# Will this change to a Trainium2 kernel pass its check?

The kernel runs 3 model parts in a row (switch, bloom560, glmedge) on the 8 cores of one Trainium2 chip. It is written with Tile and Bass and kept as a source tree under src/, which a build step joins into one file. The check builds it, runs it in the instruction-level simulator with the race detector on, and compares the outputs with a reference. The source before the change passes.

## The change

~~~diff
--- a/src/glmedge/mlp.py
+++ b/src/glmedge/mlp.py
@@ -66,7 +66,7 @@
         for m in range(FT):
             k.dve.wait(nc.tensor, hid[m // 4])
             last = nc.tensor.matmul(a.bank(BANKS[n]), a.hid3[:, m, :], a.wd3[:, m, 512 * n : 512 * n + 512], start=False, stop=m == FT - 1)
-        eng, c, copy = (nc.vector, k.dve, nc.vector.tensor_copy) if n % 2 else (nc.scalar, k.act, nc.scalar.copy)
+        eng, c, copy = (nc.scalar, k.act, nc.scalar.copy) if n % 2 else (nc.vector, k.dve, nc.vector.tensor_copy)
         pe.wait(eng, pe(last))
         c(copy((a.part3_1 if n // 2 else a.part3_0)[:, 512 * (n % 2) : 512 * (n % 2) + 512], a.bank(BANKS[n])))
         if n == 1:
@@ -78,7 +78,7 @@
     for n in range(2):
         cols, out = slice(512 * n, 512 * n + 512), a.bank(BANKS[2 * half + n])[0:16, :]
         tick = pe(nc.tensor.matmul(out, a.same16[:], parts[:, cols], start=True, stop=True))
-        eng, c, copy = (nc.vector, k.dve, nc.vector.tensor_copy) if n % 2 else (nc.scalar, k.act, nc.scalar.copy)
+        eng, c, copy = (nc.scalar, k.act, nc.scalar.copy) if n % 2 else (nc.vector, k.dve, nc.vector.tensor_copy)
         pe.wait(eng, tick)
         c(copy(y2[0:16, cols], out))
     return tick
--- a/src/switch/sections.py
+++ b/src/switch/sections.py
@@ -82,8 +82,9 @@
         queries = qkv.queries(k, 0, first_q, on_act=True)
         k.dve.wait(nc.vector, sides)
         own = qkv.own(k, 0, queries)
-        first_v = qkv.values(k, 0, qkv.project_v(k, 0, x, range(2, 4)), ones)
-        keys.append(qkv.keys(k, 1, second_k, on_act=False))
+        first_v = qkv.project_v(k, 0, x, range(2, 4))
+        keys.append(qkv.keys(k, 1, second_k, on_act=True))
+        first_v = qkv.values(k, 0, first_v, ones)
         for ticket in got_b:
             nc.vector.wait_ge(*ticket)
         k.pool.wait(nc.vector, zeros)
~~~

## Review

The diff swaps the engines of the copies in src/glmedge/mlp.py and moves keys and values in src/switch/sections.py. This look reads lines 1-80 of src/glmedge/mlp.py, up to inside the second hunk: which ticks do the functions return, and who waits for the copies?

~~~text
$ cat -n src/glmedge/mlp.py | sed -n '1,80p'
1	from src.common.arena import BF
2	from src.common.kernel import ACTF, ALU
3	from src.common.order import finished
4	from src.common.stream import landed
5	from src.glmedge.config import FT, KT
6	BANKS = (0, 1, 2, 7)
7	class Fold:
8	    def __init__(self, k, loaded):
9	        self.k, self.loaded, self.ticks = k, loaded, {}
10	        landed(k.nc.vector, *loaded["g"])
11	        self.gain = k.dve(k.nc.vector.tensor_copy(k.a.g3f[:], k.a.g3[:]))
12	    def multiply(self, name):
13	        k, s = self.k, self.k.nc.scalar
14	        k.dve.wait(s, self.gain)
15	        landed(s, self.loaded[name][0])
16	        w = k.a.w3g if name == "gate" else k.a.w3u
17	        self.ticks[name] = [k.act(s.activation(w[:, 0, t, :], w[:, 0, t, :], ACTF.Copy, scale=k.a.g3f[:, 0, t : t + 1])) for t in range(KT)]
18	    def add(self, name, tiles):
19	        k, v = self.k, self.k.nc.vector
20	        if 0 in tiles:
21	            landed(v, self.loaded[name][1])
22	        w = k.a.w3g if name == "gate" else k.a.w3u
23	        for t in tiles:
24	            k.act.wait(v, self.ticks[name][t])
25	            last = v.scalar_tensor_tensor(w[:, 0, t, :], w[:, 1, t, :], k.a.g3f[:, 1, t : t + 1], w[:, 0, t, :], op0=ALU.mult, op1=ALU.add)
26	        k.dve(last)
27	def turn(k):
28	    nc, a, act = k.nc, k.a, k.act
29	    ticks = []
30	    for half, bank in enumerate((5, 6)):
31	        out = a.bank(bank, dtype=BF)[:, 0:512]
32	        for t in range(4):
33	            last = nc.tensor.transpose(out[:, 128 * t : 128 * t + 128], a.x4n[:, 4 * half + t :: KT], a.ident[:])
34	        k.pe.wait(nc.scalar, k.pe(last))
35	        ticks.append(act(nc.scalar.copy(a.x4[:, 4 * half : 4 * half + 4, :], out.rearrange("p (k r) -> p k r", k=4))))
36	    return ticks
37	def gate_up(k, turned, touched):
38	    nc, a, pe, v, s, dve, act = k.nc, k.a, k.pe, k.nc.vector, k.nc.scalar, k.dve, k.act
39	    hid = a.hid3[:].rearrange("p m t -> p (m t)")
40	    ticks = []
41	    for i, w in enumerate((a.w3g, a.w3u)):
42	        for first, n in ((0, 4), (4, 2)):
43	            if first:
44	                k.dve.wait(nc.tensor, touched)
45	            for m in range(first, first + n):
46	                out = a.bank(3 + 2 * i + first // 4)[:, 128 * (m % 4) : 128 * (m % 4) + 128]
47	                for t in range(KT):
48	                    act.wait(nc.tensor, turned[i or t // 4])
49	                    last = nc.tensor.matmul(out, w[:, 0, t, 128 * m : 128 * m + 128], a.x4[:, t, :], start=t == 0, stop=t == KT - 1)
50	            tick = pe(last)
51	            pe.wait(v if i else s, tick)
52	            lo, hi = 128 * first, 128 * (first + n)
53	            if i == 0:
54	                gate = act(s.activation(a.gate3[:, lo:hi], a.bank(3 + first // 4)[:, 0 : hi - lo], ACTF.Silu))
55	            else:
56	                act.wait(v, gate)
57	                ticks.append(dve(v.tensor_tensor(hid[:, lo:hi], a.gate3[:, lo:hi], a.bank(5 + first // 4)[:, 0 : hi - lo], op=ALU.mult)))
58	    return ticks
59	def residual(k):
60	    a = k.a
61	    for n in range(4):
62	        k.nc.tensor.matmul(a.bank(BANKS[n]), a.own3[0:32, :], a.y1b[0:32, 512 * (n % 2) : 512 * (n % 2) + 512], start=True, stop=False)
63	def down(k, hid):
64	    nc, a, pe = k.nc, k.a, k.pe
65	    for n in range(4):
66	        for m in range(FT):
67	            k.dve.wait(nc.tensor, hid[m // 4])
68	            last = nc.tensor.matmul(a.bank(BANKS[n]), a.hid3[:, m, :], a.wd3[:, m, 512 * n : 512 * n + 512], start=False, stop=m == FT - 1)
69	        eng, c, copy = (nc.vector, k.dve, nc.vector.tensor_copy) if n % 2 else (nc.scalar, k.act, nc.scalar.copy)
70	        pe.wait(eng, pe(last))
71	        c(copy((a.part3_1 if n // 2 else a.part3_0)[:, 512 * (n % 2) : 512 * (n % 2) + 512], a.bank(BANKS[n])))
72	        if n == 1:
73	            finished(k, k.act, "part3_0")
74	            finished(k, k.dve, "part3_0")
75	def add_up(k, half):
76	    nc, a, pe = k.nc, k.a, k.pe
77	    parts, y2 = ((a.parts3_0, a.y2_0), (a.parts3_1, a.y2_1))[half]
78	    for n in range(2):
79	        cols, out = slice(512 * n, 512 * n + 512), a.bank(BANKS[2 * half + n])[0:16, :]
80	        tick = pe(nc.tensor.matmul(out, a.same16[:], parts[:, cols], start=True, stop=True))
~~~

In src/glmedge/mlp.py part3_0 is marked finished on both engines at lines 72-74, down returns no tick, and add_up begins at line 75; the shown lines stop before its waits and do not show who waits for the copies. Where are down, add_up, finished, y2 and part3 used across src/?

~~~text
$ grep -rnE 'mlp\.|add_up|finished\(|part3_|parts3_|y2_[01]|def finished' src
src/bloom560/sections.py:21:        finished(k, k.dve, "z2t")
src/bloom560/sections.py:60:        finished(k, k.dve, "own3")
src/bloom560/sections.py:61:        gelu = mlp.up(k, ready)
src/bloom560/sections.py:62:        finished(k, k.pe, *(f"wu2_{i}" for i in range(8)))
src/bloom560/sections.py:66:        fold = glm_mlp.Fold(k, loaded)
src/bloom560/sections.py:68:        finished(k, k.act, "w3g")
src/bloom560/sections.py:70:        finished(k, k.act, "g3f", "w3u")
src/bloom560/sections.py:72:        done = mlp.down(k, gelu, late)
src/bloom560/sections.py:75:        finished(k, k.dve, *"ps st2 mv2 shift2 z3 h3t gm2f bm2f junk3 r3 strip3 w3g z4".split())
src/switch/sections.py:103:        finished(k, k.dve, "flag")
src/switch/sections.py:113:        finished(k, k.act, "sent")
src/switch/sections.py:114:        finished(k, k.dve, "sent")
src/schedule.py:10:    y2 = Blocks(k, [(a.y2_0, a.y2all_0, slice(0, 1024)), (a.y2_1, a.y2all_1, slice(1024, 2048))], k.outs[2])
src/schedule.py:32:        exchange(k, [(a.parts3_0[:], a.part3_0[:]), (a.parts3_1[:], a.part3_1[:])], rearrange="R (S j) f -> S (R j) f", sizes=dict(j=16))
src/common/order.py:16:def finished(k, counter, *names):
src/glmedge/sections.py:9:        act="ps zeros gate3 part3_1 x4",
src/glmedge/sections.py:10:        dve="ps gate3 hid3 part3_1",
src/glmedge/sections.py:13:        touched = touch(k, pe="w3g own3 y1b", act="x4 gate3 part3_0", spare=4)
src/glmedge/sections.py:14:        mlp.residual(k)
src/glmedge/sections.py:16:        turned = mlp.turn(k)
src/glmedge/sections.py:19:        mlp.down(k, mlp.gate_up(k, turned, touched))
src/glmedge/sections.py:21:    with section(k, "glm_sum", pe="ps same16 parts3_0 parts3_1 zeros", act="ps zeros y2_1", dve="ps y2_1"):
src/glmedge/sections.py:22:        touch(k, pe="same16", act="y2_0", spare=4)
src/glmedge/sections.py:24:        mlp.add_up(k, 0)
src/glmedge/sections.py:25:        finished(k, k.act, "y2_0")
src/glmedge/sections.py:26:        finished(k, k.dve, "y2_0")
src/glmedge/sections.py:27:        mlp.add_up(k, 1)
src/glmedge/sections.py:28:        rest(k, "part3_1")
src/glmedge/mlp.py:71:        c(copy((a.part3_1 if n // 2 else a.part3_0)[:, 512 * (n % 2) : 512 * (n % 2) + 512], a.bank(BANKS[n])))
src/glmedge/mlp.py:73:            finished(k, k.act, "part3_0")
src/glmedge/mlp.py:74:            finished(k, k.dve, "part3_0")
src/glmedge/mlp.py:75:def add_up(k, half):
src/glmedge/mlp.py:77:    parts, y2 = ((a.parts3_0, a.y2_0), (a.parts3_1, a.y2_1))[half]
src/glmedge/front.py:18:    finished(k, dve, "y1b")
src/glmedge/front.py:27:    finished(k, dve, "y1b")
src/glmedge/plan.py:5:    **stack(A0 + 22_016, ("part3_0", [1024], BF), ("part3_1", [1024], BF), ("parts3_0", [1024], BF), ("parts3_1", [1024], BF)),
src/glmedge/plan.py:7:    **stack(WU2 + 24_576, ("y2all_0", [1024], BF), ("y2all_1", [1024], BF), ("y2_0", [1024], BF), ("y2_1", [1024], BF)),
~~~

The third hunk of the diff lies in src/switch/sections.py and moves the values step after the second keys step and puts keys on the scalar engine. This look reads around that hunk: what does first_v hold afterwards, and what follows on the queues of the engines?

~~~text
$ cat -n src/switch/sections.py | sed -n '45,124p'
45	        load.load_own_tokens(k)
46	        route.load_gates(k)
47	        columns.direct(k, a.gm1, "switch_g_m", 6)
48	        load.load_expert(k, "gate")
49	        load.load_expert(k, "up")
50	        x.square(4)
51	        k.dve.wait(nc.vector, gain)
52	        x.out(0, 1)
53	        x.square(5)
54	        x.rstd(2)
55	        x.out(0, 0)
56	        x.out(0, 2)
57	        landed(nc.tensor, got_w[qkv.K])
58	        first_k = qkv.project(k, qkv.K, 0, x)
59	        landed(nc.tensor, got_w[qkv.Q])
60	        first_q = qkv.project(k, qkv.Q, 0, x)
61	        x.square(6)
62	        x.square(7)
63	        x.rstd(3)
64	        for i in range(4, 8):
65	            x.scale(i)
66	            if i % 2:
67	                x.turn(i // 2)
68	        k.dve.wait(nc.gpsimd, k.dve.n)
69	        ones = k.pool(nc.gpsimd.memset(a.v1[:, :, :, 64:65], 1.0))
70	        late = constants.build(k)
71	        zeros = k.pool(nc.gpsimd.memset(a.mix1[:], 0.0))
72	        bloom_load.load_qkv(k, prepare.zero(k))
73	        bloom_load.load_vectors(k)
74	        columns.load_turned(k)
75	        keys = [qkv.keys(k, 0, first_k, on_act=True)]
76	        for b in range(3):
77	            x.out(1, b)
78	        landed(nc.tensor, got_w[qkv.V])
79	        keys[0][0].wait(nc.tensor, keys[0][1])
80	        qkv.project_v(k, 0, x, range(2))
81	        second_k = qkv.project(k, qkv.K, 1, x)
82	        queries = qkv.queries(k, 0, first_q, on_act=True)
83	        k.dve.wait(nc.vector, sides)
84	        own = qkv.own(k, 0, queries)
85	        first_v = qkv.values(k, 0, qkv.project_v(k, 0, x, range(2, 4)), ones)
86	        keys.append(qkv.keys(k, 1, second_k, on_act=False))
87	        for ticket in got_b:
88	            nc.vector.wait_ge(*ticket)
89	        k.pool.wait(nc.vector, zeros)
90	        k.pool.wait(nc.scalar, zeros)
91	        k.pool.wait(nc.tensor, late)
92	        attention.Attention(k, x, ones, {0: [*keys, (k.dve, own)], 1: [(k.act, first_v)]}).run()
93	def dispatch(k):
94	    a = k.a
95	    with section(
96	        k, "switch_dispatch",
97	        pe="ps ident selg compact xo got1 wo1 sel h1 zeros below mown mexp ones mall blocks nrowb",
98	        act="ps zeros junk_s rr h1",
99	        dve="ps gown gownf mown rank sel pos16 selg gall mall mine mexp nrow nrowb cnt ncmax row16 same16 counti gm1 gm1f val compact count comb expand h1 rr",
100	    ):
101	        route.sender(k)
102	        route.counts(k)
103	        finished(k, k.dve, "flag")
104	        constants.build_rows(k)
105	        k.dve(k.nc.vector.tensor_copy(a.gm1f[:], a.gm1[:]))
106	        outproj.begin(k)
107	        rest(k, "mix1")
108	        bloom_load.load_up(k, (0, 1))
109	        touch(k, pe="wo1", act="sent", dve="h1", bank=6, spare=5)
110	        warm(k, 6, 3)
111	        ticks = outproj.project(k)
112	        outproj.select(k, ticks)
113	        finished(k, k.act, "sent")
114	        finished(k, k.dve, "sent")
115	        route.turn(k, route.receiver(k))
116	def expert(k):
117	    nc, a = k.nc, k.a
118	    with section(
119	        k, "switch_experts",
120	        pe="ps sent_in compact hc w_e_gate w_e_up hid1 w_e_down expand eo zeros",
121	        act="ps zeros gm1f hc relu1 eo back wraw2 ga2f wqkv2",
122	        dve="ps gm1f hc relu1 hid1 eo back alibi2 slope2 ga2 gx2 gm2 bm2 ga2f gx2f gm2f bm2f wqkv2 wext2",
123	        pool="hid1 alibi2",
124	    ):
~~~

The grep listed the lines over src/ that match its pattern: add_up is called for both halves at src/glmedge/sections.py lines 24 and 27, with declarations of y2_0, y2_1 and part3_0 by engine. src/switch/sections.py line 92 shows that keys[1] feeds Attention. Which file under src/switch defines keys, values, project_v and own?

~~~text
$ grep -rnE 'def (keys|values|project_v|project|own|queries)\b|on_act' src
src/bloom560/outproj.py:14:def project(k):
src/bloom560/attention.py:36:    def sent(self, g, i, n, turned, on_act):
src/bloom560/qkv.py:9:    def project(self, m, steps=range(KIN), free=()):
src/switch/experts.py:11:        on_act = bank in (2, 4)
src/switch/experts.py:12:        eng, c = (nc.scalar, k.act) if on_act else (nc.vector, k.dve)
src/switch/experts.py:16:            ins = nc.scalar.activation(a.hc[:, t, :], outs[t], ACTF.Copy, scale=scale) if on_act else nc.vector.tensor_scalar_mul(a.hc[:, t, :], outs[t], scale)
src/switch/sections.py:75:        keys = [qkv.keys(k, 0, first_k, on_act=True)]
src/switch/sections.py:82:        queries = qkv.queries(k, 0, first_q, on_act=True)
src/switch/sections.py:86:        keys.append(qkv.keys(k, 1, second_k, on_act=False))
src/switch/outproj.py:10:def project(k):
src/switch/attention.py:19:        tick = qkv.queries(k, 1, qkv.project(k, qkv.Q, 1, self.tokens), on_act=False)
src/switch/attention.py:42:    def sent(self, g, i, n, turned, on_act):
src/switch/attention.py:46:        half = k.half_s if on_act else k.half
src/switch/qkv.py:15:def project(k, m, n, tokens):
src/switch/qkv.py:21:def keys(k, n, projected, on_act):
src/switch/qkv.py:23:    eng, c, copy = (nc.scalar, k.act, nc.scalar.copy) if on_act else (nc.vector, k.dve, nc.vector.tensor_copy)
src/switch/qkv.py:26:def queries(k, n, projected, on_act):
src/switch/qkv.py:28:    eng, c = (nc.scalar, k.act) if on_act else (nc.vector, k.dve)
src/switch/qkv.py:30:    return c, c(eng.activation(out, in_, ACTF.Copy, scale=0.125) if on_act else eng.tensor_scalar_mul(out, in_, 0.125))
src/switch/qkv.py:31:def own(k, n, ready):
src/switch/qkv.py:38:def project_v(k, n, tokens, parts):
src/switch/qkv.py:46:def values(k, n, projected, ones):
src/common/exchange.py:36:    def own(self):
src/common/exchange.py:47:    def own(self):
src/common/softmax.py:94:    def send(self, first, n, on_act=False):
src/common/softmax.py:100:        eng, c = (nc.scalar, k.act) if on_act else (nc.vector, k.dve)
src/common/softmax.py:102:        for out, in_ in self.sent(first // 4, at.start, n, turned[:, 128 * at.start : 128 * at.stop], on_act):
src/common/softmax.py:103:            last = self.deliver(eng, head, out, in_, on_act)
src/common/softmax.py:105:    def deliver(self, eng, head, out, in_, on_act):
src/common/softmax.py:106:        return eng.copy(out, in_) if on_act else eng.tensor_copy(out, in_)
src/common/softmax.py:139:        self.send(n - 4, 3, on_act=True)
~~~

The grep placed the declarations for the down and add_up copies in src/glmedge/sections.py lines 9 to 28 and src/glmedge/mlp.py lines 73-74, with y2_0 touched only through act at line 22. This look reads that file whole: on which engine does each section first touch part3_0 and y2_0, and in what order?

~~~text
$ cat -n src/glmedge/sections.py | sed -n '1,40p'
1	from src.common.order import finished, section
2	from src.common.stream import rest
3	from src.common.warm import touch, warm
4	from src.glmedge import mlp
5	def feed(k):
6	    with section(
7	        k, "glm_mlp",
8	        pe="ps w3g w3u x4n x4 own3 y1b hid3 wd3 zeros ident",
9	        act="ps zeros gate3 part3_1 x4",
10	        dve="ps gate3 hid3 part3_1",
11	    ):
12	        k.nc.scalar.preload_act_table_set("silu_and_others")
13	        touched = touch(k, pe="w3g own3 y1b", act="x4 gate3 part3_0", spare=4)
14	        mlp.residual(k)
15	        warm(k, 3, 5)
16	        turned = mlp.turn(k)
17	        k.pe.wait(k.nc.sync, k.pe.n)
18	        warm(k, 3, 3)
19	        mlp.down(k, mlp.gate_up(k, turned, touched))
20	def finish(k):
21	    with section(k, "glm_sum", pe="ps same16 parts3_0 parts3_1 zeros", act="ps zeros y2_1", dve="ps y2_1"):
22	        touch(k, pe="same16", act="y2_0", spare=4)
23	        warm(k, 3, 2)
24	        mlp.add_up(k, 0)
25	        finished(k, k.act, "y2_0")
26	        finished(k, k.dve, "y2_0")
27	        mlp.add_up(k, 1)
28	        rest(k, "part3_1")
~~~

The grep showed finished defined at src/common/order.py line 16. This look reads that file: what do finished and the section declarations wait on, and does an engine that is missing a declaration go unordered against the earlier users of a tile's memory?

~~~text
$ cat -n src/common/order.py | sed -n '1,80p'
1	from contextlib import contextmanager
2	class Counter:
3	    def __init__(self, tc, name, engine):
4	        self.sem, self.engine, self.n = tc.alloc_semaphore(name), engine, 0
5	        self.seen = {}
6	    def __call__(self, ins, by=1):
7	        ins.then_inc(self.sem, by)
8	        self.n += by
9	        return self.n
10	    def wait(self, engine, tick):
11	        if tick > self.seen.get(engine, 0):
12	            engine.wait_ge(self.sem, tick)
13	            self.seen[engine] = tick
14	    def reset(self):
15	        self.n, self.seen = 0, {}
16	def finished(k, counter, *names):
17	    k.early.setdefault((counter.sem, counter.n), []).extend(getattr(k.a, x)[:] for x in names)
18	@contextmanager
19	def section(k, name, **uses):
20	    counters = dict(pe=k.pe, act=k.act, dve=k.dve, pool=k.pool)
21	    for c in counters.values():
22	        c.reset()
23	    k.stream.reset()
24	    k.early, done = {}, {}
25	    with k.tc.tile_critical(name=name, done=done):
26	        yield
27	        for which, names in uses.items():
28	            c = counters[which]
29	            assert c.n, (name, which)
30	            done.setdefault((c.sem, c.n), []).extend(getattr(k.a, x)[:] for x in names.split())
31	        for key, tensors in (*k.early.items(), *k.stream.done.items()):
32	            done.setdefault(key, []).extend(tensors)
~~~

In src/common/order.py a section hands each tile, with a counter value, to done of tile_critical; nothing there covers entry. src/glmedge/sections.py lines 13 and 22 give part3_0 and y2_0 to act in touch. This look reads src/common/warm.py, imported at line 3: what does touch emit, and which returned tick guards the other engines?

~~~text
$ cat -n src/common/warm.py | sed -n '1,40p'
1	from src.common.kernel import ACTF
2	def warm(k, bank, n):
3	    out = k.a.bank(bank) if isinstance(bank, int) else bank
4	    for _ in range(n):
5	        k.nc.tensor.matmul(out, k.a.zeros[:, 0:128], k.a.zeros[:], start=True, stop=True)
6	def touch(k, pe="", act="", dve="", bank=7, spare=6):
7	    nc, column = k.nc, k.a.first_column
8	    for name in pe.split():
9	        nc.tensor.matmul(k.a.bank(bank)[0:1, 0:1], column(name), k.a.zeros[:, 0:1], start=True, stop=True)
10	    for names, eng, c, row in ((act, nc.scalar, k.act, 0), (dve, nc.vector, k.dve, 32)):
11	        cells = [column(name) for name in names.split()] + [k.a.bank(spare)[row : row + 1, 0:1]]
12	        for cell in cells:
13	            rows = slice(0, 128) if cell.shape[0] == 128 else slice(row, row + 1)
14	            last = eng.activation(cell, k.a.zeros[rows, 0:1], ACTF.Copy) if eng is nc.scalar else eng.memset(cell, 0.0)
15	        c.wait(eng, c(last))
16	    return k.dve.n
~~~

The grep pointed to src/switch/qkv.py lines 15 to 46 for project, keys, queries, own, project_v and values. This look reads that file: what does project_v return to values, which banks do keys, values and the projections share, and which waits protect them?

~~~text
$ cat -n src/switch/qkv.py | sed -n '1,60p'
1	import concourse.bass as bass
2	from src.common.kernel import ACTF
3	from src.switch.config import KT
4	Q, K, V = range(3)
5	def natural(half):
6	    return half.rearrange("p (i t q) -> p t q i", i=4, q=32)
7	def tiles(half, back=False):
8	    x = half.rearrange("p (t u) -> p t u", t=4)
9	    return (x[:, :, ::-1] if back else x).rearrange("p t (q i) -> p t q i", i=4)
10	def load_w(k, names):
11	    a, ins = k.a, k.ins
12	    return {m: k.stream.load(a.w_raw, a.w_raw[:, m, :, :], ins[f"switch_w_{'qkv'[m]}"][:, :].rearrange("(p k) c -> p k c", p=128)) for m in names}
13	def heads(k, m, t):
14	    return k.a.w_raw[:, m, t, bass.ds(k.half_t * 64, 128)]
15	def project(k, m, n, tokens):
16	    nc, a = k.nc, k.a
17	    for t in range(KT):
18	        tokens.wait(nc.tensor, "out", n, t)
19	        last = nc.tensor.matmul(a.bank({Q: 6, K: 2}[m] + n), heads(k, m, t), a.h1t[:, t, 512 * n : 512 * n + 512], start=t == 0, stop=t == KT - 1)
20	    return k.pe(last)
21	def keys(k, n, projected, on_act):
22	    nc, out, in_ = k.nc, tiles(k.a.k1[:, 512 * n : 512 * n + 512]), natural(k.a.bank(2 + n))
23	    eng, c, copy = (nc.scalar, k.act, nc.scalar.copy) if on_act else (nc.vector, k.dve, nc.vector.tensor_copy)
24	    k.pe.wait(eng, projected)
25	    return c, c(copy(out, in_))
26	def queries(k, n, projected, on_act):
27	    nc, out, in_ = k.nc, tiles(k.a.qf1[:, 512 * n : 512 * n + 512], back=True), natural(k.a.bank(6 + n))
28	    eng, c = (nc.scalar, k.act) if on_act else (nc.vector, k.dve)
29	    k.pe.wait(eng, projected)
30	    return c, c(eng.activation(out, in_, ACTF.Copy, scale=0.125) if on_act else eng.tensor_scalar_mul(out, in_, 0.125))
31	def own(k, n, ready):
32	    cols = slice(512 * n, 512 * n + 512)
33	    ready[0].wait(k.nc.vector, ready[1])
34	    return k.dve(k.nc.vector.tensor_scalar_mul(k.a.qa1[:, cols], k.a.qf1[:, cols], k.a.sides[:, 0:1]))
35	def shared(k):
36	    return k.dve(k.nc.vector.tensor_scalar_mul(k.a.qb1[:], k.a.qf1[:, bass.ds(k.half * 512, 512)], k.a.sides[:, 1:2]))
37	VALUES = (2, 5)
38	def project_v(k, n, tokens, parts):
39	    nc, a = k.nc, k.a
40	    for i in parts:
41	        at = 512 * n + 128 * i
42	        for t in range(KT):
43	            tokens.wait(nc.tensor, "out", n, t)
44	            last = nc.tensor.matmul(a.bank(VALUES[n])[:, 128 * i : 128 * i + 128], a.h1t[:, t, at : at + 128], heads(k, V, t), start=t == 0, stop=t == KT - 1)
45	    return k.pe(last)
46	def values(k, n, projected, ones):
47	    a, s = k.a, k.nc.scalar
48	    k.pe.wait(s, projected)
49	    k.pool.wait(s, ones)
50	    v = a.bank(VALUES[n]).rearrange("p (i c) -> p i c", i=4)
51	    for head, at in ((0, k.half_s * 64), (1, 64 - k.half_s * 64)):
52	        last = s.copy(a.v1[:, 4 * n : 4 * n + 4, head, 0:64], v[:, :, bass.ds(at, 64)])
53	    return k.act(last)
~~~

Both sections in src/glmedge/sections.py open tile_critical, called in src/common/order.py line 25. How does the library turn the first use of a tile inside such a block into waits: once per tile on the first engine, or on each engine that uses it?

~~~text
$ grep -rnE 'tile_critical|critical' lib/concourse
(library or docs, not printed)
~~~

Line 14 of src/common/warm.py writes column(name) on scalar, and line 15 makes only that same engine wait. Hazards: DVE writing y2_0 columns 0 to 511 against that touch; part3_0 likewise; keys[1] on ACT against Attention; bank 2 and 3 reuse. The library grep pointed to lib/concourse/tile_rust.pyi line 849, not yet read. Does src/common/arena.py, imported in src/glmedge/mlp.py line 1, define first_column, and which cells does it cover?

~~~text
$ cat -n src/common/arena.py | sed -n '1,70p'
1	from concourse import mybir
2	BF, F32, I32 = mybir.dt.bfloat16, mybir.dt.float32, mybir.dt.int32
3	SIZE = {BF: 2, F32: 4, I32: 4}
4	BYTES = 210_944
5	W0 = 0
6	WD2, WU2, WO2, WQ2 = 0, 65_536, 131_072, 147_456
7	A0 = 158_208
8	C0 = 206_848
9	def nbytes(free, dtype):
10	    n = SIZE[dtype]
11	    for x in free:
12	        n *= x
13	    return n
14	class Arena:
15	    def __init__(self, tc, *plans):
16	        nc = tc.nc
17	        nc.alloc_sbuf_tensor("arena", [128, BYTES], mybir.dt.uint8)
18	        base = nc.sbuf_base - BYTES
19	        self.plan = {}
20	        for plan in plans:
21	            for name, (offset, free, dtype) in plan.items():
22	                assert name not in self.plan and offset % 32 == 0 and offset + nbytes(free, dtype) <= BYTES, name
23	                self.plan[name] = (offset, free, dtype)
24	                setattr(self, name, nc.alloc_sbuf_tensor_at(name, [128, *free], dtype, offset=base + offset))
25	        self.ps = nc.alloc_psum_tensor("ps", [128, 4096], F32)
26	    def first_column(self, name):
27	        column = getattr(self, name)[:]
28	        while len(column.shape) > 2:
29	            column = column[:, 0]
30	        return column[:, 0:1]
31	    def bank(self, b, n=1, dtype=F32):
32	        view = self.ps[:, 512 * b : 512 * (b + n)]
33	        return view if dtype == F32 else view.bitcast(dtype)
34	def stack(base, *items, end=BYTES):
35	    plan, at = {}, base
36	    for name, free, dtype in items:
37	        plan[name] = (at, free, dtype)
38	        at += -(-nbytes(free, dtype) // 32) * 32
39	    assert at <= end, (items[-1][0], at, end)
40	    return plan
~~~

Yes: src/common/arena.py lines 26-30 give column 0 of all 128 partitions, so the scalar touch of y2_0 overlaps the copy into rows 0-15, columns 0-511 of src/glmedge/mlp.py lines 79-83. lib/concourse/tile_rust.pyi line 849 was named by the earlier library grep as tile_critical. What does it order at entry, and does it order anything between engines inside the body?

~~~text
$ cat -n lib/concourse/tile_rust.pyi | sed -n '847,926p'
(library or docs, not printed)
~~~

The stub lines show the signature of tile_critical with done, but no statement on ordering inside the body; that stays open. src/switch/sections.py line 92 passes keys and first_v to Attention, and the grep placed its code in src/switch/attention.py. Are the needs of keys[1] waited on through the counter given, now k.act, and before PE reads k1 or writes banks 2 and 3?

~~~text
$ cat -n src/switch/attention.py | sed -n '1,60p'
1	import concourse.bass as bass
2	from src.common.softmax import Units, spread
3	from src.switch import qkv
4	class Attention(Units):
5	    units = [(0, i, 1024) for i in range(8)] + [(1, i, 1024) for i in range(4)]
6	    on_dve = (1, 3, 5, 7, 9)
7	    def __init__(self, k, tokens, ones, ready):
8	        super().__init__(k)
9	        a = k.a
10	        self.key, self.v = a.k1, a.v1
11	        self.s, self.p, self.pt, self.nat, self.negm, self.rec, self.back = a.s1, a.p1, a.pt1, a.nat1, a.negm1, a.rec1, a.flip
12	        self.tokens, self.ones, self.ready = tokens, ones, ready
13	    def first_v(self):
14	        qkv.project_v(self.k, 1, self.tokens, range(2))
15	    def second_v(self):
16	        self.v1 = qkv.values(self.k, 1, qkv.project_v(self.k, 1, self.tokens, range(2, 4)), self.ones)
17	    def second_q(self):
18	        k = self.k
19	        tick = qkv.queries(k, 1, qkv.project(k, qkv.Q, 1, self.tokens), on_act=False)
20	        self.ready[4] = [(k.dve, qkv.own(k, 1, tick))]
21	    def shared_q(self):
22	        self.ready[8] = [(self.k.dve, qkv.shared(self.k))]
23	    def score(self, u):
24	        for counter, tick in self.ready.get(u, ()):
25	            counter.wait(self.k.nc.tensor, tick)
26	        super().score(u)
27	    def turn(self, u, *only):
28	        if u == 1:
29	            self.k.act.wait(self.k.nc.tensor, self.v1)
30	        super().turn(u, *only)
31	    def mix(self, u):
32	        if u == 0:
33	            self.k.act.wait(self.k.nc.tensor, self.v1)
34	        super().mix(u)
35	    def q(self, head, tile):
36	        return (self.k.a.qb1 if head else self.k.a.qa1)[:, 128 * tile : 128 * tile + 128]
37	    def bias(self, head, tile, n):
38	        table, at = (self.k.a.bias_b, 128 * (3 - tile)) if head else (self.k.a.bias_a, 128 * (7 - tile))
39	        return table[:, at : at + n]
40	    def weights(self, p, j):
41	        return p[:, 512 * (j // 4) + j % 4 : 512 * (j // 4) + 512 : 4]
42	    def sent(self, g, i, n, turned, on_act):
43	        k = self.k
44	        if g < 2:
45	            return spread(k.a.mix1[0:64, :, 64 * g : 64 * g + 64], i, n, turned)
46	        half = k.half_s if on_act else k.half
47	        return spread(Shifted(k.a.mix1[64:128, :, :], half * 64), i, n, turned)
48	    def run(self):
49	        super().run({
50	            (1, "score"): self.first_v, (2, "score"): self.second_v, (3, "score"): self.second_q, (6, "mix"): self.shared_q,
51	        })
52	class Shifted:
53	    def __init__(self, tile, at):
54	        self.tile, self.at = tile, at
55	    def __getitem__(self, key):
56	        rows, receivers, columns = key
57	        return self.tile[rows, receivers, bass.ds(self.at + columns.start, columns.stop - columns.start)]
58	    def rearrange(self, pattern, **sizes):
59	        return self.tile[:, :, bass.ds(self.at, 64)].rearrange(pattern, **sizes)
~~~

Yes: src/switch/attention.py lines 23-26 wait for each ready entry through its own counter on nc.tensor, so keys[1] on k.act is covered before score(0); the writes to banks 2 and 3 in src/common/softmax.py stay unread. No wait was found between the scalar touch of y2_0 and the vector copy over the same column. Does the check report that pair?

## Verdict

1. The change gives columns 0-511 of part3_0, part3_1, y2_0 and y2_1 to vector and columns 512-1023 to scalar. It also moves the second switch keys to scalar, ahead of values.
2. Switch: In src/switch/qkv.py keys (line 24) and values (line 48) wait for the PE ticks; keys returns its counter, now k.act, with the tick (line 25), and values returns the tick alone (line 53), which src/switch/sections.py line 92 pairs with k.act. src/switch/attention.py lines 23-26 wait on that counter. The reuse of banks 2 and 3 in src/common/softmax.py was not read; it stays open with low weight.
3. part3_0: src/glmedge/sections.py line 13 has scalar touch column 0. Before, scalar also overwrote it. Now vector does, but src/glmedge/mlp.py lines 54-57 make vector wait for the gate tick, which scalar issues after the touch. Closed.
4. y2_0: src/glmedge/sections.py line 22 makes scalar write first_column, which is column 0 of 128 partitions (src/common/arena.py lines 26-30). Before, the copy of columns 0-511 ran on scalar behind its own wait (src/common/warm.py line 15). Now vector writes rows 0-15 of that column and waits for the PE tick of line 80. Touch, warm and add_up make PE wait for no act tick in their code, and vector's touch waits for its own counter.
5. The y2_0 pair weighs most: two engines write the same cells with no order between them. The stub of tile_critical did not state ordering inside the body; a hidden order is unlikely. Data race.

Forecast: data race.

## The check

~~~text
tile_stack_switch_bloom560_glmedge.py: 40 modules, 1743 lines
E   concourse.bass_interp.WorkerRaceCondition: Worker process crashed during simulation: 1 (exit code 1), 2 (exit code 1), 3 (exit code 1), 4 (exit code 1), 5 (exit code 1), 6 (exit code 1), 7 (exit code 1), 8 (exit code 1)
E   Worker 1 raised bass_rust.RaceCondition: Single-core race (core 0)
E   WRITE(timed_kernel/y2_0_245) without proper synchronization with prior op WRITE(timed_kernel/y2_0_245) which is Activation instruction #197, but this WRITE is only synchronized with Activation instructions through #196.
E   Prior Instruction I-3721 : ACT Activation wait:S[load10]>=64 out=[dt.bfloat16@timed_kernel/y2_0_245_set:[[1024, 128], [1, 1]]] in=[dt.bfloat16@timed_kernel/zeros_105_set:[[512, 128], [1, 1]], 0, 1, 0] func=ActivationFunctionType.Copy  layer=timed_kernel
E   Current Instruction I-3730 : DVE TensorCopy wait:S[load10]>=64 out=[dt.bfloat16@timed_kernel/y2_0_245_set:[[1024, 16], [1, 512]]] in=[dt.float32@ps_set:[[4096, 16], [1, 512]]]  update:S[dve]++1 layer=timed_kernel
E   Prior WRITE AP: PhysicalAccessPattern(ap=[[1024, 128], [1, 1]], offset=0, dtype=dt.bfloat16, dynamic_ap_info=None, memref='timed_kernel/y2_0_245', memsetref='timed_kernel/y2_0_245_set', shape_register=None, bass_ap=None)
E   Current WRITE AP: PhysicalAccessPattern(ap=[[1024, 16], [1, 512]], offset=0, dtype=dt.bfloat16, dynamic_ap_info=None, memref='timed_kernel/y2_0_245', memsetref='timed_kernel/y2_0_245_set', shape_register=None, bass_ap=None)
E   Shadow view of prior WRITE:1952
E   Shadow view of current WRITE:1996
E   Prior Instruction Traceback:
E     File "test_sim_stack_switch_bloom560_glmedge.py", line 1161, in test_tile_stack_switch_bloom560_glmedge
E       _rtest()
E     File "test_sim_stack_switch_bloom560_glmedge.py", line 867, in test_tile_stack_switch_bloom560_glmedge
E       _ret = tile_stack_switch_bloom560_glmedge_kernel(tc, ins, outs)
E     File "src/main.py:29, in tile_stack_switch_bloom560_glmedge_kernel
E       schedule__run(k)
E     File "src/schedule.py:33, in schedule__run
E       glmedge_sections__finish(k)
E     File "src/glmedge/sections.py:22, in glmedge_sections__finish
E       common_warm__touch(k, pe="same16", act="y2_0", spare=4)
E     File "src/common/warm.py:14, in common_warm__touch
E       last = eng.activation(cell, k.a.zeros[rows, 0:1], common_kernel__ACTF.Copy) if eng is nc.scalar else eng.memset(cell, 0.0)
E   Current Instruction Traceback:
E     File "test_sim_stack_switch_bloom560_glmedge.py", line 1161, in test_tile_stack_switch_bloom560_glmedge
E       _rtest()
E     File "test_sim_stack_switch_bloom560_glmedge.py", line 867, in test_tile_stack_switch_bloom560_glmedge
E       _ret = tile_stack_switch_bloom560_glmedge_kernel(tc, ins, outs)
E     File "src/main.py:29, in tile_stack_switch_bloom560_glmedge_kernel
E       schedule__run(k)
E     File "src/schedule.py:33, in schedule__run
E       glmedge_sections__finish(k)
E     File "src/glmedge/sections.py:24, in glmedge_sections__finish
E       glmedge_mlp__add_up(k, 0)
E     File "src/glmedge/mlp.py:83, in glmedge_mlp__add_up
E       c(copy(y2[0:16, cols], out))
E   caused by RuntimeError: in instruction I-3730: OpDebugInfo(OpDebugInfoData { op_name: None, tensorizer_id: None, filename: Some("tile_stack_switch_bloom560_glmedge.py"), lineno: Some(935), bass_funcname: Some("glmedge_mlp__add_up"), kernel_name: Some("test_tile_stack_switch_bloom560_glmedge:timed_kernel"), 
E   (The other workers' errors are in this exception's `raised`, and on stderr.)
1 failed
~~~

## Finding the cause

Yes: the check reports the y2_0 pair, ACT instruction I-3721 from src/common/warm.py line 14 against DVE TensorCopy I-3730 from add_up. This patch moves the touch of y2_0 to the engine that now overwrites the touched column. Does the check pass with that order?

The message names a WRITE of y2_0 by DVE TensorCopy I-3730 (add_up, half 0) after a WRITE by ACT Activation I-3721, instruction #197, while DVE is synchronized with ACT only through #196. I-3721 is the touch of src/glmedge/sections.py line 22, act="y2_0", which writes column 0 of 128 rows. I-3730 writes 16 rows and 512 columns from column 0, so 16 cells coincide. In src/common/warm.py line 15 each engine waits only for its own counter, and the pe.wait before the copy follows a matmul for which the code writes no wait on an ACT tick. The second hunk in src/glmedge/mlp.py gave the n=0 copy to vector; before it, scalar wrote both, ordered by its own wait. The scalar copy now takes columns 512 to 1023, which the touch does not reach.

~~~diff
--- a/src/glmedge/sections.py
+++ b/src/glmedge/sections.py
@@ -19,7 +19,7 @@
         mlp.down(k, mlp.gate_up(k, turned, touched))
 def finish(k):
     with section(k, "glm_sum", pe="ps same16 parts3_0 parts3_1 zeros", act="ps zeros y2_1", dve="ps y2_1"):
-        touch(k, pe="same16", act="y2_0", spare=4)
+        touch(k, pe="same16", dve="y2_0", spare=4)
         warm(k, 3, 2)
         mlp.add_up(k, 0)
         finished(k, k.act, "y2_0")
~~~

The check likely passes. Vector writes column 0 of y2_0 by memset and waits for its own counter before the copy of columns 0 to 511; scalar writes the disjoint columns 512 to 1023. The exchanged engines for the copies stay as the change intended.

~~~text
tile_stack_switch_bloom560_glmedge.py: 40 modules, 1743 lines
Relative error of output 0 in the simulator: 4.140e-03
Relative error of output 1 in the simulator: 6.874e-03
Relative error of output 2 in the simulator: 7.981e-03
1 passed
~~~

## Why

In src/glmedge/sections.py line 22, touch made scalar write column 0 of y2_0 on all 128 partitions. The second hunk in src/glmedge/mlp.py gave vector the copy into columns 0 to 511 of rows 0 to 15, so 16 cells coincide. Vector waited for the matmul's PE tick, but the race detector found it synchronized with Activation instructions only through #196, while the touch was #197. Worker 1's RaceCondition names that pair; with the touch of y2_0 moved to vector, and no other edit, the check passed. The runs do not test the switch hunk apart from the rest. In these versions, y2_0 held when one engine both touched column 0 and copied columns 0 to 511, and failed when scalar touched and vector copied without waiting for that touch.

Read before the verdict: src/glmedge/mlp.py:1-80, src/switch/sections.py:45-124, src/glmedge/sections.py:1-40, src/common/order.py:1-80, src/common/warm.py:1-40, src/switch/qkv.py:1-60, src/common/arena.py:1-70, lib/concourse/tile_rust.pyi:847-926, src/switch/attention.py:1-60.
